# Will this change to a Trainium2 kernel pass its check?

The kernel runs 3 model parts in a row (vith, minicpm2, bitnet) on the 8 cores of one Trainium2 chip. It is written with Tile and Bass and kept as a source tree under src/, which a build step joins into one file. The check builds it, runs it in the instruction-level simulator with the race detector on, and compares the outputs with a reference. The source before the change passes.

## The change

~~~diff
--- a/src/bitnet/plan.py
+++ b/src/bitnet/plan.py
@@ -16,13 +16,13 @@
     Load("b_wu", "bitnet_w_up", "(p k) n -> p k n"),
 ]
 def plan(a):
-    a.buf("b_kn", (P, PAIRS // 4, 4, c.HD), BF16, "v_qkv", "v_ffnB")
+    a.buf("b_kn", (P, PAIRS // 4, 4, c.HD), BF16, "v_qkv", "m_ffnA2")
     a.buf("b_kT", (P, PAIRS, PAST), BF16, "v_out", "b_attn")
     a.buf("b_vn", (PAST, PAIRS, c.HD), BF16, "m_qkvB", "b_attn")
     a.buf("b_wqkv", (P, c.TILES, Q_OWN + 2 * KV_OWN), BF16, "m_qkvA", "b_qkv")
-    a.buf("b_wo", (P, c.TILES, Q_OWN), BF16, "m_ffnB", "b_out")
+    a.buf("b_wo", (P, c.TILES, Q_OWN), BF16, "m_ffnA", "b_out")
     a.buf("b_wg", (P, c.TILES, FF_OWN), BF16, "m_ffnB", "b_ffn")
-    a.buf("b_wu", (P, c.TILES, FF_OWN), BF16, "b_out", "b_ffn", over="v_hidden")
+    a.buf("b_wu", (P, c.TILES, FF_OWN), BF16, "b_attn", "b_ffn")
     a.buf("b_wd", (c.FF_P, CORES, c.FF_TILES, Q_OWN), BF16, "b_attn", "end")
     a.buf("b_rope", (P, P), BF16, "start", "b_attn")
     a.buf("b_gm", (c.T, Q_OWN), BF16, "start", "b_out")
--- a/src/common/down.py
+++ b/src/common/down.py
@@ -7,10 +7,9 @@
 def hidden(k, cfg, g, f):
     last = f == cfg.FF_TILES - 1
     return k.buf(f"{cfg.name}_last{g.name}")[:] if last else k.buf(f"{cfg.name}_hid{g.name}")[:, f, :]
-def partial(k, cfg, g, w, w_tile, part):
-    nc, tokens, hid = k.nc, g.tokens, [hidden(k, cfg, g, f) for f in range(cfg.FF_TILES)]
-    tiles = (*(k.buf(f"{cfg.name}_{n}{g.name}") for n in ("hid", "last")), w_tile, part)
-    for a in range(0, cfg.TILES, PAIR):
+def partial(k, name, moving, w, buffers, part):
+    nc, (rows, tokens), n = k.nc, moving[0].shape, part.shape[2]
+    for a in range(0, n, PAIR):
         bank, acc = k.banks.whole("mm", (P, PAIR, tokens))
         out = part[:, :, a : a + PAIR, :].rearrange("p s m t -> p m s t")
         moved = acc.rearrange("p m (s t) -> p m s t", s=CORES)
@@ -18,14 +17,18 @@
             groups = []
             for m in range(PAIR):
                 cols = slice((a + m) * P, (a + m + 1) * P)
-                groups.append((acc[:, m, :], [(w[: cfg.FF_P, f, cols], hid[f]) for f in range(cfg.FF_TILES)]))
+                groups.append((acc[:, m, :], [(w[:rows, i, cols], x) for i, x in enumerate(moving)]))
             if not a:
                 return accumulate_last(nc, groups)
             return [accumulate(nc, *g) for g in groups][-1]
         def move(on_dve):
             return nc.vector.tensor_copy(out, moved) if on_dve else nc.scalar.copy(out, moved)
-        k.pipeline.step("down", (bank, *tiles), fill, move)
+        k.pipeline.step(name, (bank, *buffers, part), fill, move)
         yield
+def project(k, cfg, g, w, w_tile, part):
+    moving = [hidden(k, cfg, g, f) for f in range(cfg.FF_TILES)]
+    buffers = [k.buf(f"{cfg.name}_{n}{g.name}") for n in ("hid", "last")]
+    yield from partial(k, "down", moving, w, (*buffers, w_tile), part)
 def folded(k, recv):
     tiles, mine = recv.shape[2], recv.shape[3]
     acc = k.bank("ac", (P, tiles, mine))
--- a/src/common/softmax.py
+++ b/src/common/softmax.py
@@ -21,7 +21,7 @@
         k.nc.tensor.transpose(ps[:, b, :], it.p[:, b * P : (b + 1) * P], k.buf("ident")[:])
     it.pT = k.scratch((P, 4, P), BF16, "pT", 2)
     k.copy(it.pT[:, : it.blocks, :], ps)
-def attend(k, cfg, chunks, blocks_of, scores, values, out_of, done):
+def attend(k, cfg, chunks, blocks_of, scores, values, out_of, done=lambda t: None):
     heads = cfg.HEADS
     items = [Item(t, h, blocks_of(t)) for t in chunks for h in range(heads)]
     rows = {t: Rows(k, cfg, out_of(t)) for t in chunks}
--- a/src/minicpm2/attention.py
+++ b/src/minicpm2/attention.py
@@ -1,6 +1,5 @@
 from src.common import softmax
-from src.common.dims import CORES, P
-from src.common.exchange import box, scatter_mix
+from src.common.dims import P
 from src.minicpm2.config import C as c
 def query(k, h):
     rows = slice(c.HD, P) if h == 1 else slice(0, c.HD)
@@ -15,9 +14,5 @@
         nc.tensor.matmul(ps[:, here], lhsT=k.buf("ident")[:], rhs=k.buf("causal")[:], start=False, stop=True)
     def out_of(t):
         return mix[:, t - g.first, :].rearrange("p (h e) -> p h e", h=c.HEADS)
-    def done(t):
-        if t == g.range[-1]:
-            out = box(k, f"{g.name}1", CORES, c.COLS)[: g.mine]
-            scatter_mix(k, out, mix[:])
-    yield from softmax.attend(k, c, g.range, lambda t: t + 1, scores, lambda it, b: k.buf("m_v")[:, b, :], out_of, done)
+    yield from softmax.attend(k, c, g.range, lambda t: t + 1, scores, lambda it, b: k.buf("m_v")[:, b, :], out_of)
 
--- a/src/minicpm2/config.py
+++ b/src/minicpm2/config.py
@@ -3,4 +3,5 @@
 TURNED = 32
 Q, K = C.COLS, C.HD
 IN_TILES = 10
+MIX_P, MIX_TILES = 96, Q // 96
 
--- a/src/minicpm2/ffn.py
+++ b/src/minicpm2/ffn.py
@@ -26,7 +26,7 @@
         yield
 def run(k, g):
     yield from up(k, g)
-    yield from down.partial(k, c, g, k.buf("m_wdown"), k.buf("m_wdown"), k.buf("m_part"))
+    yield from down.project(k, c, g, k.buf("m_wdown"), k.buf("m_wdown"), k.buf("m_part"))
 def send(k, g):
     scatter_tiles(k, arrived(k, g), k.buf("m_part")[:])
 def arrived(k, g):
--- a/src/minicpm2/out_proj.py
+++ b/src/minicpm2/out_proj.py
@@ -1,10 +1,25 @@
-from src.common import norms, residual, vectors
-from src.common.dims import CORES
-from src.common.exchange import box, tiles
+from src.common import down, norms, vectors
+from src.common.dims import BF16, CORES, P
+from src.common.exchange import box, scatter_tiles, tiles
+from src.common.residual import add_scaled
 from src.minicpm2.config import C as c
+from src.minicpm2.config import MIX_P, MIX_TILES
+def turn(k, g):
+    mix, out = k.buf(f"m_mix{g.name}"), k.buf(f"m_mixT{g.name}")
+    ps = k.bank("tr", (MIX_P, MIX_TILES, g.tokens), BF16)
+    for t in range(g.chunks):
+        for i in range(MIX_TILES):
+            k.nc.tensor.transpose(ps[:, i, t * P : (t + 1) * P], mix[:, t, i * MIX_P : (i + 1) * MIX_P], k.buf("ident")[:])
+    k.copy(out[:], ps)
 def project(k, g):
-    mix = box(k, f"{g.name}1", c.D)[: g.mine]
-    yield from residual.project(k, c, mix, [k.buf("m_wo0"), k.buf("m_wo1")], k.buf(f"m_mixT{g.name}"), k.buf(f"m_x{g.name}")[:], k.buf(f"m_x1{g.name}")[:])
+    turn(k, g)
+    yield
+    mixT, w, part = k.buf(f"m_mixT{g.name}"), k.buf("m_wo"), k.buf("m_sum")
+    yield from down.partial(k, "out", [mixT[:, i, :] for i in range(MIX_TILES)], w, (mixT, w), part)
+    scatter_tiles(k, box(k, f"{g.name}1", CORES, c.TILES, g.mine), part[:])
+def finish(k, g):
+    acc = down.folded(k, box(k, f"{g.name}1", CORES, c.TILES, g.mine))
+    add_scaled(k, k.buf(f"m_x1{g.name}")[:], acc, c.Y_SCALE, k.buf(f"m_x{g.name}")[:])
 def normalize(k, g):
     x1, h2 = k.buf(f"m_x1{g.name}")[:], k.buf(f"m_h2{g.name}")[:]
     k.nc.vector.tensor_mul(h2, x1, norms.over_tokens(vectors.cols(k, "minicpm2_g_m"), g.mine))
--- a/src/minicpm2/plan.py
+++ b/src/minicpm2/plan.py
@@ -3,16 +3,17 @@
 from src.common.groups import GROUPS
 from src.common.stream import Load
 from src.minicpm2.config import C as c
-from src.minicpm2.config import K, Q, TURNED
+from src.minicpm2.config import K, MIX_P, MIX_TILES, Q, TURNED
 ALL = ("core_a", "core_b", "hbm")
 SHARDS = {f"minicpm2_{n}": (None, ALL) for n in ("w_q", "w_k", "w_v", "w_gate", "w_up")}
-SHARDS["minicpm2_w_down"] = (ALL, None)
+SHARDS |= {f"minicpm2_{n}": (ALL, None) for n in ("w_o", "w_down")}
 VECTORS = [("minicpm2_g_a", c.TILES, P), ("minicpm2_g_m", c.TILES, P)]
 LOADS = [
     Load("m_wqkv", "minicpm2_w_q", cols=(0, Q)),
     Load("m_wqkv", "minicpm2_w_k", cols=(Q, Q + K)),
     Load("m_wqkv", "minicpm2_w_v", cols=(Q + K, Q + 2 * K)),
 ]
+OUT_LOADS = [Load("m_wo", "minicpm2_w_o", p=MIX_P)]
 DOWN_LOADS = [Load("m_wdown", "minicpm2_w_down", p=c.FF_P)]
 PHASES = {"A": ("v_ffnB", "m_qkvA", "m_qkvB", "m_ffnA", "m_ffnB"), "B": ("m_qkvA", "m_qkvB", "m_ffnA2", "b_attn", "b_out")}
 def plan(a):
@@ -21,9 +22,9 @@
     a.buf("m_perm", (P, P), BF16, "start", "m_qkvB")
     a.buf("m_sign", (P, 3), F32, "start", "v_attn")
     a.buf("m_wqkv", (P, c.TILES, Q + 2 * K), BF16, "v_qkv", "m_qkvB")
-    for half in range(2):
-        a.buf(f"m_wo{half}", (P, c.TILES // 2, c.D), BF16, "v_out", "m_ffnA2")
-    a.buf("m_wgu", (P, 2, c.TILES, c.FF_TILES * c.FF_P), BF16, "m_qkvA", "b_attn", over="v_hidden")
+    a.buf("m_wo", (MIX_P, MIX_TILES, c.D), BF16, "v_qkv", "m_ffnA2")
+    a.buf("m_sum", (P, CORES, c.TILES, GROUPS[0].mine), BF16, "m_qkvB", "m_ffnA2")
+    a.buf("m_wgu", (P, 2, c.TILES, c.FF_TILES * c.FF_P), BF16, "v_out", "b_attn")
     a.buf("m_wdown", (c.FF_P, c.FF_TILES, c.D), BF16, "v_ffnA", "b_out")
     a.buf("m_qA", (P, c.T), BF16, "m_qkvA", "m_qkvB")
     a.buf("m_qB", (c.HD, c.T), BF16, "m_qkvA", "m_qkvB")
@@ -35,16 +36,12 @@
         a.buf(f"m_x{g.name}", (P, c.TILES, n), BF16, arrive, "m_ffnA2")
         a.buf(f"m_h{g.name}", (P, c.TILES, n), BF16, arrive, attn)
         a.buf(f"m_mix{g.name}", (P, g.chunks, c.COLS), BF16, attn, out)
-        a.buf(f"m_mixT{g.name}", (P, c.TILES, n), BF16, out, out)
+        a.buf(f"m_mixT{g.name}", (MIX_P, MIX_TILES, g.tokens), BF16, out, out)
         a.buf(f"m_x1{g.name}", (P, c.TILES, n), F32, out, leave)
         a.buf(f"m_h2{g.name}", (P, c.TILES, n), BF16, out, ffn)
         down.plan(a, c, g, *{"A": ("m_ffnA", "m_ffnA"), "B": ("m_ffnB2", "b_out")}[g.name])
         a.buf(f"m_y{g.name}", (P, c.TILES, n), BF16, leave, "b_ffn")
         a.buf(f"m_rows{g.name}", (n, c.D + (1024 if g is GROUPS[0] else 0)), BF16, leave, "b_ffn")
-def load_out(k, stream, half):
-    tile, n = k.buf(f"m_wo{half}"), c.TILES // 2
-    src = k.ins["minicpm2_w_o"].rearrange("(p k) n -> p k n", p=P)[:, half * n : (half + 1) * n, :]
-    stream.fill(tile, [(tile[:], src)])
 def load_hidden(k, stream):
     tile = k.buf("m_wgu")
     copies = [(tile[:, i], k.ins[n].rearrange("(k p) n -> p k n", p=P)) for i, n in enumerate(("minicpm2_w_gate", "minicpm2_w_up"))]
--- a/src/schedule.py
+++ b/src/schedule.py
@@ -78,33 +78,29 @@
 WINDOWS = [
     900, *[430] * 7,
     *[350] * 3, *[300] * 4,
-    *[350] * 4, *[350] * 5, *[400] * 7,
+    *[400] * 3, *[280] * 4, *[250] * 7,
     500, 400, 400, 400, 700, 700, *[400] * 4, *[400] * 6, 0,
 ]
 def load_later(k, stream):
     issue = lambda loads: lambda: stream.issue(loads)
-    out = lambda half: lambda: m_plan.load_out(k, stream, half)
     hidden, values, down = (lambda f=f: f(k, stream) for f in (m_plan.load_hidden, b_cache.load_values, b_plan.load_down))
-    first, b = (out(0), out(1), hidden, issue(m_plan.DOWN_LOADS)), b_plan.LOADS
+    first, b = (hidden, issue(m_plan.DOWN_LOADS)), b_plan.LOADS
     stream.later(WINDOWS, *first, issue(b[:3]), values, issue(b[3:4]), issue(b[4:5]), issue(b[5:]), down)
 def vith_middle(k, stream):
     b_cache.load_keys(k, stream)
-    stream.issue(m_plan.LOADS)
+    stream.issue(m_plan.LOADS + m_plan.OUT_LOADS)
     load_later(k, stream)
-    run(v_attention.run(k))
+    run(weave(v_attention.run(k), *spread(v_ffn.fold_bias(k), 1)))
     stream.window()
     run(v_out_proj.project(k, A))
     run(weave(v_out_proj.normalize(k, A), *spread(v_out_proj.project(k, B), 1)))
     k.keys = b_cache.turn_keys(k)
-    fill = chain(call(v_ffn.fold_bias, k), limit(k.keys, 5))
-    run(weave(v_out_proj.normalize(k, B), *spread(fill, 1, times=3, count=2)))
-    keep_warm(k, 2)
+    run(weave(v_out_proj.normalize(k, B), *spread(limit(k.keys, 5), 1, times=3, count=2)))
 def vith_to_minicpm2(k, stream):
     scale = m_qkv.scale_weights(k)
     run(weave(v_ffn.run(k, A), *spread(stream.windows(7), 2), *spread(scale, 1, times=6, count=2)))
     first = chain(call(v_handover.finish, k, A), m_norm_in.run(k, A))
     run(weave(v_ffn.run(k, B), (5, first, 2), (6, first, 1), (7, first, 0)))
-    run(k.keys)
     run(weave(m_qkv.heads(k, A), *spread(stream.windows(3), 3)))
     v_handover.finish(k, B)
     second = m_norm_in.run(k, B)
@@ -112,16 +108,20 @@
     loads = stream.windows(4)
     run(weave(m_attention.run(k, A), (1, second, 1), (2, second, 0), *spread(loads, 4)))
 def minicpm2(k, stream):
-    project, norms = m_out_proj.project(k, A), m_out_proj.normalize(k, A)
-    project = weave(project, *spread(stream.windows(4), 1))
-    run(weave(m_qkv.heads(k, B), (2, chain(project, limit(norms, 1)), 0), (3, norms, 1), (4, norms, 0)))
-    ffn = m_ffn.run(k, A)
-    run(weave(m_attention.run(k, B), *spread(ffn, 3), *spread(stream.windows(5), 4)))
+    run(m_out_proj.project(k, A))
+    heads = weave(m_qkv.heads(k, B), *spread(stream.windows(3), 2))
+    run(limit(heads, 4))
+    norms, ffn = m_out_proj.normalize(k, A), m_ffn.run(k, A)
+    m_out_proj.finish(k, A)
+    run(limit(norms, 1), weave(heads, (1, norms, 0)))
+    run(weave(m_attention.run(k, B), *spread(ffn, 3), *spread(stream.windows(4), 5)))
+    run(limit(ffn, 2), m_out_proj.project(k, B))
     run(weave(ffn, *spread(stream.windows(7), 1)))
     m_ffn.send(k, A)
-    run(m_out_proj.project(k, B))
+    m_out_proj.finish(k, B)
     rows = chain(*(v_handover.turn_rows(k, g) for g in (A, B)))
     run(weave(m_out_proj.normalize(k, B), *spread(rows, 1, times=2, count=2)))
+    run(k.keys)
     run(b_norm_in.run(k))
 def minicpm2_to_bitnet(k, stream):
     ffn = m_ffn.run(k, B)
--- a/src/vith/ffn.py
+++ b/src/vith/ffn.py
@@ -12,6 +12,7 @@
     acc = k.bank("st", (P, n))
     for f in range(n):
         accumulate(nc, acc[:, f : f + 1], [(w[:, i, f * P : (f + 1) * P], b[:, i : i + 1]) for i in range(c.TILES)])
+        yield
     nc.vector.tensor_add(k.buf("v_bup")[:], acc, vectors.cols(k, "vith_b_up"))
 def up(k, g):
     nc, h = k.nc, box(k, f"{g.name}0", CORES, c.TILES, g.mine)
@@ -29,6 +30,6 @@
 def run(k, g):
     part = k.buf("v_part")
     yield from up(k, g)
-    yield from down.partial(k, c, g, plan.w_down(k), k.buf("v_hidden"), part)
+    yield from down.project(k, c, g, plan.w_down(k), k.buf("v_hidden"), part)
     scatter_tiles(k, box(k, f"{g.name}1", CORES, c.TILES, g.mine), part[:])
 
~~~

## Review

The change reorders loads, moves buffer lifetimes and replaces the minicpm2 output projection. exchange.py holds the wire. How are exchange boxes named, shaped, sent and waited for?

~~~text
$ cat -n src/common/exchange.py | sed -n '1,73p'
1	from dataclasses import dataclass
2	from src.common.dims import BF16, F32, P, WORLD
3	BOXES = {
4	    "A0": (P, 3072),
5	    "A1": (P, 3840),
6	    "B0": (P, 3072),
7	    "B1": (P, 3072),
8	    "X": (P, 320),
9	}
10	SCALES = {"A": 0, "B": 32}
11	FLOATS = {"scales": (64, 256), "sums": (8, 96)}
12	def plan(arena, first, last):
13	    for name, (p, cols) in BOXES.items():
14	        arena.buf(f"box_{name}", (p, cols), BF16, first, last)
15	    for name, shape in FLOATS.items():
16	        arena.buf(f"box_{name}", shape, F32, first, last)
17	@dataclass
18	class Move:
19	    out: object
20	    src: object
21	    how: dict
22	def gather(out, src, pattern):
23	    return Move(out, src, dict(repeat=pattern))
24	def scatter(out, src, pattern):
25	    return Move(out, src, dict(rearrange=pattern))
26	class Wire:
27	    def __init__(self, k, stack, sends, dram):
28	        self.dram = {name: k.nc.dram_tensor(name, list(shape), BF16) for name, shape in dram.items()}
29	        boxes = [k.buf(f"box_{name}")[:] for name in (*BOXES, *FLOATS)]
30	        whole = [t[tuple(slice(None) for _ in t.shape)] for t in self.dram.values()]
31	        self.cc = stack.enter_context(k.tc.collective(replica_groups=WORLD, shared_outs=[*boxes, *whole], sems=sends))
32	        self.sems = list(self.cc.sems)
33	    def take(self):
34	        return self.sems.pop(0)
35	    def begin(self, *moves):
36	        return self._add((self.take(), 0, []), moves)
37	    def finish(self, begun, *moves):
38	        sem, total, outs = self._add(begun, moves)
39	        self.cc.wait_inc(sem, total, acquire=outs)
40	    def send(self, *moves):
41	        self.finish(self.begin(*moves))
42	    def _add(self, begun, moves):
43	        sem, total, outs = begun
44	        for m in moves:
45	            total += self.cc.remote_dma_broadcast_einops(m.out, m.src, remote_sem=sem, **m.how)
46	        return sem, total, [*outs, *(m.out for m in moves)]
47	    @property
48	    def sent(self):
49	        return self.cc.last_trigger
50	def box(k, name, *dims):
51	    n, letters = 1, "abcd"[: len(dims)]
52	    for d in dims:
53	        n *= d
54	    v = k.buf(f"box_{name}")[:, :n]
55	    if len(dims) == 1:
56	        return v
57	    sizes = dict(zip(letters[:-1], dims))
58	    return v.rearrange(f"p ({' '.join(letters)}) -> p {' '.join(letters)}", **sizes)
59	def tiles(out, src):
60	    flat = src.rearrange("p m t -> p (m t)")
61	    return gather(out.rearrange("p r m t -> p r (m t)"), flat, "R p f -> S p R f")
62	def scale_row(k, group, n):
63	    at = SCALES[group]
64	    return k.buf("box_scales")[at : at + 1, : n * 8].rearrange("p (r m) -> p r m", m=n)
65	def scales(k, group, row):
66	    return gather(scale_row(k, group, row.shape[1]), row, "R p n -> S p R n")
67	def sums(k, row):
68	    return gather(k.buf("box_sums")[:], row, "R p n -> S (R p) n")
69	def scatter_tiles(k, out, src):
70	    flat = lambda t: t.rearrange("p r m t -> p r (m t)")
71	    k.wire.send(scatter(flat(out), flat(src), "R p S f -> S p R f"))
72	def scatter_mix(k, out, src):
73	    k.wire.send(scatter(out, src, "R (S j) t n -> S (t j) R n"))
~~~

Each box is one tile in every core; lines 35 to 40 give each send one semaphore with a running total. The change hands the projection to the shared down module. What do partial, folded and plan look like before the change?

~~~text
$ cat -n src/common/down.py | sed -n '1,33p'
1	from src.common.dims import BF16, CORES, P
2	from src.common.matmul import accumulate, accumulate_last, fold
3	PAIR = 2
4	def plan(arena, cfg, g, first, last):
5	    arena.buf(f"{cfg.name}_hid{g.name}", (cfg.FF_P, cfg.FF_TILES - 1, g.tokens), BF16, first, last)
6	    arena.buf(f"{cfg.name}_last{g.name}", (cfg.FF_P, g.tokens), BF16, first, last)
7	def hidden(k, cfg, g, f):
8	    last = f == cfg.FF_TILES - 1
9	    return k.buf(f"{cfg.name}_last{g.name}")[:] if last else k.buf(f"{cfg.name}_hid{g.name}")[:, f, :]
10	def partial(k, cfg, g, w, w_tile, part):
11	    nc, tokens, hid = k.nc, g.tokens, [hidden(k, cfg, g, f) for f in range(cfg.FF_TILES)]
12	    tiles = (*(k.buf(f"{cfg.name}_{n}{g.name}") for n in ("hid", "last")), w_tile, part)
13	    for a in range(0, cfg.TILES, PAIR):
14	        bank, acc = k.banks.whole("mm", (P, PAIR, tokens))
15	        out = part[:, :, a : a + PAIR, :].rearrange("p s m t -> p m s t")
16	        moved = acc.rearrange("p m (s t) -> p m s t", s=CORES)
17	        def fill():
18	            groups = []
19	            for m in range(PAIR):
20	                cols = slice((a + m) * P, (a + m + 1) * P)
21	                groups.append((acc[:, m, :], [(w[: cfg.FF_P, f, cols], hid[f]) for f in range(cfg.FF_TILES)]))
22	            if not a:
23	                return accumulate_last(nc, groups)
24	            return [accumulate(nc, *g) for g in groups][-1]
25	        def move(on_dve):
26	            return nc.vector.tensor_copy(out, moved) if on_dve else nc.scalar.copy(out, moved)
27	        k.pipeline.step("down", (bank, *tiles), fill, move)
28	        yield
29	def folded(k, recv):
30	    tiles, mine = recv.shape[2], recv.shape[3]
31	    acc = k.bank("ac", (P, tiles, mine))
32	    fold(k.nc, acc.rearrange("p m t -> p (m t)"), k.buf("ident")[:], [recv[:, r, :, :].rearrange("p m t -> p (m t)") for r in range(CORES)])
33	    return acc
~~~

down.partial uses banks.whole and pipeline.step. Which lines in src/common/groups.py define mine and tokens?

~~~text
$ grep -rnE . src/common/groups.py
1:from dataclasses import dataclass
2:from src.common.dims import CORES, OWN, P
3:@dataclass(frozen=True)
4:class Group:
5:    name: str
6:    first: int
7:    chunks: int
8:    @property
9:    def tokens(self):
10:        return self.chunks * P
11:    @property
12:    def mine(self):
13:        return self.chunks * OWN
14:    @property
15:    def cols(self):
16:        return slice(self.first * P, self.first * P + self.tokens)
17:    @property
18:    def range(self):
19:        return range(self.first, self.first + self.chunks)
20:A, B = Group("A", 0, 2), Group("B", 2, 2)
21:GROUPS = (A, B)
22:def group_of(t):
23:    return next(g for g in GROUPS if t in g.range)
24:def in_order(gathered, i, g):
25:    return gathered[:, :, i, :].rearrange("p r (t j) -> p t r j", t=g.chunks)
26:def by_owner(gathered, i):
27:    return gathered[:, :, i, :]
28:assert CORES * OWN == P
~~~

groups.py gives mine as chunks times OWN. The configs set the models. What numbers do they hold?

~~~text
$ grep -rnE 'Layer\(|C = |T=|D=|HD|HEADS|SCALE' src
src/minicpm2/handover.py:7:    add_scaled(k, k.buf(f"m_y{g.name}")[:], acc, c.Y_SCALE, k.buf(f"m_x1{g.name}")[:])
src/minicpm2/config.py:2:C = Layer("minicpm2", T=512, D=1536, HEADS=3, HD=64, FF_P=120, FF_TILES=4, EPS=1e-6, SCALE=0.125, Y_SCALE=0.194)
src/minicpm2/config.py:4:Q, K = C.COLS, C.HD
src/minicpm2/rope.py:10:    nc.vector.memset(s[:, 1:2], c.SCALE)
src/minicpm2/rope.py:11:    nc.vector.memset(s[: c.HD, 2:3], c.SCALE)
src/minicpm2/rope.py:12:    nc.vector.memset(s[c.HD :, 2:3], 1.0)
src/minicpm2/rope.py:33:        nc.tensor.matmul(other[:, i, :], lhsT=k.buf("m_perm")[:], rhs=raw[:, i, :], start=True, stop=True)
src/minicpm2/plan.py:29:    a.buf("m_qB", (c.HD, c.T), BF16, "m_qkvA", "m_qkvB")
src/minicpm2/plan.py:31:    a.buf("m_v", (P, CHUNKS, c.HD), BF16, "m_qkvA", "m_qkvB")
src/minicpm2/attention.py:6:    rows = slice(c.HD, P) if h == 1 else slice(0, c.HD)
src/minicpm2/attention.py:14:        nc.tensor.matmul(ps, lhsT=q[:, here], rhs=key[:, : (it.t + 1) * P], start=True, stop=False)
src/minicpm2/attention.py:15:        nc.tensor.matmul(ps[:, here], lhsT=k.buf("ident")[:], rhs=k.buf("causal")[:], start=False, stop=True)
src/minicpm2/attention.py:17:        return mix[:, t - g.first, :].rearrange("p (h e) -> p h e", h=c.HEADS)
src/minicpm2/qkv.py:28:    lo, hi, every = slice(0, c.HD), slice(c.HD, P), slice(0, P)
src/minicpm2/qkv.py:34:    acc = k.bank("mm", (c.HD, g.tokens))
src/minicpm2/qkv.py:36:    cols = k.scratch((c.HD, g.tokens), BF16, "pT", 2)
src/minicpm2/qkv.py:37:    nc.vector.tensor_mul(cols[:], acc, r[: c.HD, :])
src/minicpm2/qkv.py:38:    ps = k.bank("tr", (P, g.chunks, c.HD), BF16)
src/minicpm2/qkv.py:40:        nc.tensor.transpose(ps[:, t, :], cols[:, t * P : (t + 1) * P], k.buf("ident")[: c.HD, : c.HD])
src/common/layer.py:7:    HEADS: int
src/common/layer.py:8:    HD: int
src/common/layer.py:12:    SCALE: float
src/common/layer.py:13:    Y_SCALE: float = 1.0
src/common/layer.py:19:        return self.HEADS * self.HD
src/common/matmul.py:4:        inst = nc.tensor.matmul(out, lhsT=lhsT, rhs=rhs, start=i == 0, stop=i == last)
src/common/matmul.py:11:        inst = nc.tensor.matmul(out, lhsT=lhsT, rhs=rhs, start=at == 0, stop=i == n - 1, skip_group_check=True)
src/common/matmul.py:16:        nc.tensor.matmul(out, lhsT=lhsT, rhs=rhs, start=i == 0, stop=i == last)
src/common/matmul.py:22:        k.nc.tensor.matmul(out, lhsT=k.buf("ident")[:], rhs=k.buf("warm")[:], start=True, stop=True)
src/common/exchange.py:10:SCALES = {"A": 0, "B": 32}
src/common/exchange.py:63:    at = SCALES[group]
src/common/softmax.py:25:    heads = cfg.HEADS
src/common/softmax.py:48:        self.k, self.heads, self.hd, self.out = k, cfg.HEADS, cfg.HD, out
src/common/softmax.py:59:            nc.tensor.matmul(self.acc[:, it.h, :], lhsT=it.pT[:, b, :], rhs=values(it, b), start=b == 0, stop=b == it.blocks - 1)
src/common/norms.py:2:from src.common.exchange import SCALES, scale_row, scales
src/common/norms.py:26:    k.nc.tensor.matmul(ps, lhsT=column, rhs=k.buf("ident32")[:n, :n], start=True, stop=True)
src/common/norms.py:40:    nc.tensor.matmul(sums, lhsT=k.buf("ones32")[:], rhs=part[:], start=True, stop=True)
src/common/norms.py:45:    row, at = scale_row(k, g.name, g.mine), SCALES[g.name]
src/common/norms.py:49:    k.nc.tensor.matmul(out, lhsT=k.buf("ones32")[at : at + 1, :], rhs=row, start=True, stop=True)
src/common/norms.py:53:    row, at = scale_row(k, group, n).rearrange("p r m -> p (r m)")[:, :tokens], SCALES[group]
src/common/norms.py:55:    k.nc.tensor.matmul(out, lhsT=row, rhs=k.buf("ones32")[at : at + 1, :1], start=True, stop=True)
(97 lines in all)
~~~

config.py:2 gives D 1536, three heads of 64 and so COLS 192. The lifetimes of loaded tiles depend on when their loads are issued. How does stream.py cut loads into windows?

~~~text
$ cat -n src/common/stream.py | sed -n '1,80p'
1	from dataclasses import dataclass
2	from src.common.dims import P, size
3	RING = 8
4	FULL = (RING, 512 * 1024)
5	WINDOW = (6, 160 * 1024)
6	@dataclass
7	class Load:
8	    buf: str
9	    src: str
10	    layout: str = "(k p) n -> p k n"
11	    p: int = P
12	    cols: tuple = ()
13	class Stream:
14	    def __init__(self, k):
15	        self.k, self.n, self.at = k, 0, 0
16	        self.depth, self.piece = FULL
17	        self.sems = [k.tc.alloc_semaphore(f"stream{i}") for i in range(RING)]
18	        self.gate, self.open = k.tc.alloc_semaphore("gate"), 0
19	        self.todo, self.sizes, self.left = [], None, 0
20	    def later(self, kbs, *loads):
21	        self.depth, self.piece = WINDOW
22	        self.todo, self.sizes, self.next = list(loads), [kb * 1024 for kb in kbs], 0
23	        self.left = self.sizes[0]
24	    def window(self, n=1):
25	        for _ in range(n):
26	            with self.k.tc.tile_critical(name=f"window{self.open}", done={}):
27	                self.k.nc.tensor.nop().then_inc(self.gate, 1)
28	            self.open += 1
29	        while self.todo and self.next < self.open:
30	            self.todo.pop(0)()
31	    def windows(self, times):
32	        for _ in range(times):
33	            self.window()
34	            yield
35	    def fill(self, tile, copies):
36	        pieces = [(self._window_of(d), d, s) for dst, src in copies for d, s in split(dst, src, self.piece)]
37	        sync, self.n, opened = self.k.nc.sync, self.n + 1, 0
38	        sems = [self.sems[(self.at + i) % self.depth] for i in range(min(self.depth, len(pieces)))]
39	        self.at += len(pieces)
40	        done = {(s, 16 * len(range(j, len(pieces), self.depth))): [tile[:]] for j, s in enumerate(sems)}
41	        with self.k.tc.tile_critical(name=f"load{self.n}", done=done):
42	            for i, (window, dst, src) in enumerate(pieces):
43	                sem, turn = sems[i % self.depth], i // self.depth
44	                if turn:
45	                    sync.wait_ge(sem, 16 * turn)
46	                if window > opened:
47	                    sync.wait_ge(self.gate, window)
48	                    opened = window
49	                sync.dma_start(out=dst, in_=src).then_inc(sem, 16)
50	    def _window_of(self, dst):
51	        if self.sizes is None:
52	            return 0
53	        while self.left <= 0 and self.next + 1 < len(self.sizes):
54	            self.next += 1
55	            self.left += self.sizes[self.next]
56	        self.left -= total(dst)
57	        return self.next + 1
58	    def issue(self, loads):
59	        for buf in dict.fromkeys(load.buf for load in loads):
60	            tile, copies = self.k.buf(buf), []
61	            for load in (x for x in loads if x.buf == buf):
62	                src = self.k.ins[load.src].rearrange(load.layout, p=load.p)
63	                a, b = load.cols or (0, src.shape[2])
64	                copies.append((tile[: load.p, :, a:b], src))
65	            self.fill(tile, copies)
66	def total(v):
67	    n = size(v.dtype)
68	    for d in v.shape:
69	        n *= d
70	    return n
71	def split(dst, src, most):
72	    k, n = dst.shape[1], -(-total(dst) // most)
73	    step = max(1, k // n)
74	    whole = [(dst[:, i : min(i + step, k)], src[:, i : min(i + step, k)]) for i in range(0, k, step)]
75	    parts = -(-n // k)
76	    if parts == 1 or len(dst.shape) != 3:
77	        return whole
78	    wide = -(-dst.shape[2] // parts)
79	    return [(d[:, :, a : a + wide], s[:, :, a : a + wide]) for d, s in whole for a in range(0, dst.shape[2], wide)]
80	def burst(k, name, tile, copies, engine):
~~~

stream.py:46-48 waits for a count of PE nops before the first piece of a later window. The bitnet buffers that moved start with its plan. Which LOADS slices name b_wqkv, b_wo, b_wg and b_wu, and how does load_down place b_wd?

~~~text
$ cat -n src/bitnet/plan.py | sed -n '1,51p'
1	from src.bitnet.config import C as c
2	from src.bitnet.config import FF_LAST, FF_OWN, IN_TILES, KV, KV_OWN, PAIRS, PAST, Q_OWN, SEQ
3	from src.common.dims import BF16, CORES, F32, OWN, P
4	from src.common.stream import Load
5	ALL = ("core_a", "core_b", "hbm")
6	SHARDS = {f"bitnet_{n}": (None, ALL) for n in ("w_q", "w_k", "w_v", "w_o", "w_gate", "w_up", "w_down")}
7	SHARDS |= {f"bitnet_{n}": (ALL, None, None, None) for n in ("k_past", "v_past")}
8	SHARDS["bitnet_g_m"] = (ALL,)
9	VECTORS = [("bitnet_g_a", c.TILES, P)]
10	LOADS = [
11	    Load("b_wqkv", "bitnet_w_q", cols=(0, Q_OWN)),
12	    Load("b_wqkv", "bitnet_w_k", cols=(Q_OWN, Q_OWN + KV_OWN)),
13	    Load("b_wqkv", "bitnet_w_v", cols=(Q_OWN + KV_OWN, Q_OWN + 2 * KV_OWN)),
14	    Load("b_wo", "bitnet_w_o"),
15	    Load("b_wg", "bitnet_w_gate", "(p k) n -> p k n"),
16	    Load("b_wu", "bitnet_w_up", "(p k) n -> p k n"),
17	]
18	def plan(a):
19	    a.buf("b_kn", (P, PAIRS // 4, 4, c.HD), BF16, "v_qkv", "v_ffnB")
20	    a.buf("b_kT", (P, PAIRS, PAST), BF16, "v_out", "b_attn")
21	    a.buf("b_vn", (PAST, PAIRS, c.HD), BF16, "m_qkvB", "b_attn")
22	    a.buf("b_wqkv", (P, c.TILES, Q_OWN + 2 * KV_OWN), BF16, "m_qkvA", "b_qkv")
23	    a.buf("b_wo", (P, c.TILES, Q_OWN), BF16, "m_ffnB", "b_out")
24	    a.buf("b_wg", (P, c.TILES, FF_OWN), BF16, "m_ffnB", "b_ffn")
25	    a.buf("b_wu", (P, c.TILES, FF_OWN), BF16, "b_out", "b_ffn", over="v_hidden")
26	    a.buf("b_wd", (c.FF_P, CORES, c.FF_TILES, Q_OWN), BF16, "b_attn", "end")
27	    a.buf("b_rope", (P, P), BF16, "start", "b_attn")
28	    a.buf("b_gm", (c.T, Q_OWN), BF16, "start", "b_out")
29	    a.buf("b_rms", (P, c.T), F32, "b_out", "b_ffn")
30	    a.buf("b_rms_diag", (c.T, c.T), F32, "b_out", "b_ffn")
31	    a.buf("b_cs_row", (2, P), BF16, "start", "v_attn")
32	    a.buf("b_cs", (P, 2), F32, "start", "v_attn")
33	    a.buf("b_h", (P, IN_TILES, OWN), BF16, "m_ffnB", "b_qkv")
34	    a.buf("b_hT", (P, IN_TILES, c.T), BF16, "m_ffnB", "b_qkv")
35	    a.buf("b_qkv", (c.T, Q_OWN + 2 * KV_OWN), BF16, "m_ffnB", "b_attn")
36	    a.buf("b_cols", (P, c.HEADS + 2 * KV, SEQ), BF16, "b_attn", "b_attn")
37	    a.buf("b_turned", (P, c.HEADS + KV, SEQ), BF16, "b_attn", "b_attn")
38	    a.buf("b_mix", (P, c.HEADS, SEQ), BF16, "b_attn", "b_out")
39	    a.buf("b_mixT", (P, c.HEADS, c.T), BF16, "b_out", "b_out")
40	    a.buf("b_x1", (c.T, Q_OWN), F32, "b_out", "end")
41	    a.buf("b_x1h", (c.T, Q_OWN), BF16, "b_out", "b_ffn")
42	    a.buf("b_ssq", (c.T, 1), F32, "b_out", "b_ffn")
43	    a.buf("b_h2T", (P, c.TILES, c.T), BF16, "b_out", "b_ffn")
44	    a.buf("b_hid", (c.FF_P, c.FF_TILES, c.T), BF16, "b_ffn", "end")
45	    a.buf("b_y2", (c.T, Q_OWN), BF16, "end", "end")
46	def load_down(k, stream):
47	    tile, full = k.buf("b_wd"), c.FF_P * (c.FF_TILES - 1)
48	    rows = k.ins["bitnet_w_down"].rearrange("(r l) n -> r l n", r=CORES)
49	    copies = [(tile[:, :, f, :], rows[:, f * c.FF_P : (f + 1) * c.FF_P, :].rearrange("r p n -> p r n")) for f in range(c.FF_TILES - 1)]
50	    copies.append((tile[:FF_LAST, :, c.FF_TILES - 1, :], rows[:, full:, :].rearrange("r p n -> p r n")))
51	    stream.fill(tile, copies)
~~~

m_wgu is 24 pieces of 120 KiB and m_wdown 12. What are the sizes of the bitnet weights?

~~~text
$ cat -n src/bitnet/config.py | sed -n '1,13p'
1	from src.common.dims import CORES
2	from src.common.layer import Layer
3	C = Layer("bitnet", T=96, D=2560, HEADS=20, HD=128, FF_P=128, FF_TILES=4, EPS=1e-6, SCALE=0.088388348)
4	IN_TILES = 12
5	KV = 5
6	GROUP = C.HEADS // KV
7	SEQ = C.T // CORES
8	PAST = 128
9	PAIRS = SEQ * KV
10	Q_OWN, KV_OWN = C.D // CORES, KV * C.HD // CORES
11	FF_OWN = 3456 // CORES
12	FF_LAST = FF_OWN - 3 * C.FF_P
13	SENDERS = C.T // 16
~~~

The up pass of the minicpm2 ffn reads box A0 or B0, by group, and m_wgu. How does it read them?

~~~text
$ cat -n src/minicpm2/ffn.py | sed -n '1,33p'
1	from src.common import down, norms
2	from src.common.dims import ACT, ALU, CORES, F32, P
3	from src.common.exchange import box, scatter_tiles
4	from src.common.groups import by_owner
5	from src.common.matmul import accumulate
6	from src.minicpm2.config import C as c
7	def up(k, g):
8	    nc, h, w = k.nc, box(k, f"{g.name}0", CORES, c.TILES, g.mine), k.buf("m_wgu")
9	    both = k.scratch((P, g.tokens), F32, "norm_both", 2)
10	    for f in range(c.FF_TILES):
11	        cols = slice(f * c.FF_P, (f + 1) * c.FF_P)
12	        gate, rise = (k.bank("mm", (c.FF_P, g.tokens)) for _ in range(2))
13	        accumulate(nc, gate, [(w[:, 0, m, cols], by_owner(h, m)) for m in range(c.TILES)])
14	        if f == 0:
15	            r = norms.rows_of(k, g)
16	            nc.vector.scalar_tensor_tensor(both[:], r, 0.5, r, ALU.mult, ALU.mult)
17	        pair = k.scratch((P, 2, g.tokens), F32, "row32", 3)
18	        t, s = pair[: c.FF_P, 0, :], pair[: c.FF_P, 1, :]
19	        nc.vector.tensor_mul(t, gate, r[: c.FF_P, :])
20	        nc.scalar.activation(t, t, ACT.Tanh, scale=0.5)
21	        nc.vector.tensor_mul(s, gate, both[: c.FF_P, :])
22	        nc.vector.scalar_tensor_tensor(s, t, 1.0, s, ALU.add, ALU.mult)
23	        yield
24	        accumulate(nc, rise, [(w[:, 1, m, cols], by_owner(h, m)) for m in range(c.TILES)])
25	        nc.vector.tensor_mul(down.hidden(k, c, g, f), s, rise)
26	        yield
27	def run(k, g):
28	    yield from up(k, g)
29	    yield from down.partial(k, c, g, k.buf("m_wdown"), k.buf("m_wdown"), k.buf("m_part"))
30	def send(k, g):
31	    scatter_tiles(k, arrived(k, g), k.buf("m_part")[:])
32	def arrived(k, g):
33	    return box(k, "A1", CORES, c.TILES, g.mine)
~~~

New windows 23 to 29 end at 10230 KiB; b_wo ends at 10240 KiB with its last piece in window 29, so stream.py:29 issues b_wg there, before phase m_ffnB. What does Tile do when tiles with given offsets overlap?

~~~text
$ grep -rnE 'overlap|offset=|explicit offset|release' docs
(library or docs, not printed)
~~~

The hits point to docs/trainium-docs/programming-models/02-tile.md lines 48 to 61: hand-placed tiles may overlap and Tile adds waits to the first write. What happens there when the older tile is still used afterwards?

~~~text
$ cat -n docs/trainium-docs/programming-models/02-tile.md | sed -n '46,76p'
(library or docs, not printed)
~~~

By line 48 of the Tile page, where tiles placed with offset= overlap, the first write to one waits until every tile that was written before it on the same bytes has been used for the last time. The new turn copies mix columns in chunk order, while down.partial splits columns as owner-major. Do the heads produce tokens in natural order rather than owner order?

~~~text
$ cat -n src/minicpm2/qkv.py | sed -n '1,41p'
1	from src.common import norms, vectors
2	from src.common.dims import BF16, CORES, P
3	from src.common.exchange import box
4	from src.common.groups import in_order
5	from src.common.matmul import accumulate, accumulate_by
6	from src.minicpm2 import rope
7	from src.minicpm2.config import IN_TILES as n
8	from src.minicpm2.config import C as c
9	from src.minicpm2.config import K, Q
10	def scale_weights(k):
11	    w, gain = k.buf("m_wqkv"), vectors.cols(k, "minicpm2_g_a")
12	    for m in range(c.TILES):
13	        k.nc.vector.tensor_scalar_mul(w[:, m, :], w[:, m, :], gain[:, m : m + 1])
14	        yield
15	def rows_in(k, g, m):
16	    return in_order(box(k, f"{g.name}0", CORES, n, g.mine), m % n, g)
17	def heads(k, g):
18	    nc, w, kk = k.nc, k.buf("m_wqkv"), k.buf("m_kk")
19	    acc = k.bank("mm", (P, 2, g.tokens))
20	    for i in (1, 0):
21	        accumulate(nc, acc[:, i, :], [(w[:, m, i * P : (i + 1) * P], rows_in(k, g, m)) for m in range(c.TILES)])
22	        if i:
23	            r = norms.rows_of(k, g, ordered=True)
24	        yield
25	    raw = k.scratch((P, 2, g.tokens), BF16, "pT", 2)
26	    nc.vector.tensor_mul(raw[:], acc, norms.over_tiles(r, 2))
27	    yield from values(k, g, r)
28	    lo, hi, every = slice(0, c.HD), slice(c.HD, P), slice(0, P)
29	    outs = [(1, hi, kk[hi, g.cols]), (1, lo, k.buf("m_qB")[:, g.cols]), (0, every, k.buf("m_qA")[:, g.cols])]
30	    yield from rope.turn(k, raw[:], g, outs)
31	    nc.scalar.copy(kk[lo, g.cols], kk[hi, g.cols])
32	def values(k, g, r):
33	    nc, w = k.nc, k.buf("m_wqkv")
34	    acc = k.bank("mm", (c.HD, g.tokens))
35	    yield from accumulate_by(nc, acc, [(w[:, m, Q + K :], rows_in(k, g, m)) for m in range(c.TILES)], c.TILES // 2)
36	    cols = k.scratch((c.HD, g.tokens), BF16, "pT", 2)
37	    nc.vector.tensor_mul(cols[:], acc, r[: c.HD, :])
38	    ps = k.bank("tr", (P, g.chunks, c.HD), BF16)
39	    for t in range(g.chunks):
40	        nc.tensor.transpose(ps[:, t, :], cols[:, t * P : (t + 1) * P], k.buf("ident")[: c.HD, : c.HD])
41	    nc.scalar.copy(k.buf("m_v")[:, g.first : g.first + g.chunks, :], ps)
~~~

qkv.py:16 reads rows through in_order. The residual m_x belongs to tokens that its core owns. What are OWN and CORES?

~~~text
$ cat -n src/common/dims.py | sed -n '1,14p'
1	from concourse import mybir
2	P = 128
3	CORES = 8
4	WORLD = [list(range(CORES))]
5	F32 = mybir.dt.float32
6	BF16 = mybir.dt.bfloat16
7	ALU = mybir.AluOpType
8	ACT = mybir.ActivationFunctionType
9	AX = mybir.AxisListType
10	CHUNKS = 4
11	OWN = 16
12	BANK_F32 = 512
13	def size(dtype):
14	    return 4 if dtype == F32 else 2
~~~

dims.py gives OWN 16, CORES 8. So columns enter mixT chunk-major, while the send cuts them into runs of 32. Does the run end with wrong values?

## Verdict

1. The change replaces scatter_mix and residual.project by a partial product per core, a scatter of sums, and a fold. It also moves loads and buffers.
2. Token order. qkv.py:16 and groups.py:24-25 put heads in order t, r, j, so mix row p of chunk t belongs to core p//16. Before, exchange.py:73 scattered with "R (S j) t n -> S (t j) R n", giving core S the tokens t*128+16S+j.
3. Now turn writes chunk t at columns t*128 onward. partial splits columns "(s t)" with s=8, so core s gets columns 32s to 32s+31: core 0 gets tokens 0-31 instead of 0-15 and 128-143. The ffn avoids this with by_owner (ffn.py:13). finish adds these sums to m_x of other tokens. This fires.
4. Windows: the new list has 46 windows, the old one 48. b_wo ends at 10240 KiB, its last piece in window 29 (9980 to 10230), so b_wg is issued before m_ffnB; by 02-tile.md line 48 its first write waits for the last use of those overlapped tiles that were written before it. Only the sync queue should wait: likely no cycle.
5. Open: the solved offsets, so memory fit. Weighed lower than 3.

Forecast: wrong values.

## The check

~~~text
tile_stack_vith_minicpm2_bitnet.py: 49 modules, 1749 lines
Relative error of output 0 in the simulator: 3.502e-03
Relative error of output 1 in the simulator: 8.248e-02
Relative error of output 2 in the simulator: 1.427e-01
E   AssertionError: relative error 8.247948e-02 > 2e-2 in output 1
E   assert 0.08247947729269671 < 0.02
1 failed
~~~

## Finding the cause

The run ended with wrong values: output 0 is close, outputs 1 and 2 are off. Output 2 could follow from output 1 or be a second fault. From what does bitnet's norm_in take its input?

~~~text
$ cat -n src/bitnet/norm_in.py | sed -n '1,31p'
1	from src.bitnet.config import C as c
2	from src.bitnet.config import IN_TILES as n
3	from src.bitnet.config import Q_OWN, SENDERS
4	from src.common import down, norms
5	from src.common.dims import CORES, OWN, P
6	from src.common.exchange import box, scales, scatter, tiles
7	from src.common.groups import A
8	from src.common.residual import add_scaled
9	from src.minicpm2 import ffn
10	from src.minicpm2.config import C as M
11	def run(k):
12	    h, x1 = k.buf("b_h")[:], k.buf("m_x1A")[:]
13	    acc = down.folded(k, ffn.arrived(k, A))
14	    add_scaled(k, h, acc[:, :, :OWN], M.Y_SCALE, x1[:, :, :OWN])
15	    begun = k.wire.begin(tiles(box(k, "A0", CORES, n, OWN), h))
16	    sq = norms.square(k, h)
17	    add_scaled(k, k.buf("m_yA")[:], acc, M.Y_SCALE, x1)
18	    yield
19	    r = norms.inverse_rms(k, sq, [m % n for m in range(c.TILES)], c.EPS)
20	    yield
21	    k.wire.finish(begun, scales(k, "A", norms.turn(k, r)))
22	def send_rows(k):
23	    rows, d = k.buf("m_rowsA")[:OWN, :], n * P
24	    k.nc.gpsimd.tensor_copy(rows[:, d:], rows[:, : c.D - d])
25	    k.wire.send(scatter(box(k, "X", Q_OWN), rows, "R j (S n) -> S (R j) n"))
26	def in_order(k):
27	    src = box(k, "A0", CORES, n, OWN)[:, :SENDERS, :, :].rearrange("p r m j -> p m r j")
28	    out = k.buf("b_hT")[:].rearrange("p m (r j) -> p m r j", j=OWN)
29	    half = n // 2
30	    k.nc.vector.tensor_copy(out[:, :half], src[:, :half])
31	    k.nc.scalar.copy(out[:, half:], src[:, half:])
~~~

The patch belongs in turn of the changed projection. What are its exact lines now, and is CORES imported there?

~~~text
$ cat -n src/minicpm2/out_proj.py | sed -n '1,27p'
1	from src.common import down, norms, vectors
2	from src.common.dims import BF16, CORES, P
3	from src.common.exchange import box, scatter_tiles, tiles
4	from src.common.residual import add_scaled
5	from src.minicpm2.config import C as c
6	from src.minicpm2.config import MIX_P, MIX_TILES
7	def turn(k, g):
8	    mix, out = k.buf(f"m_mix{g.name}"), k.buf(f"m_mixT{g.name}")
9	    ps = k.bank("tr", (MIX_P, MIX_TILES, g.tokens), BF16)
10	    for t in range(g.chunks):
11	        for i in range(MIX_TILES):
12	            k.nc.tensor.transpose(ps[:, i, t * P : (t + 1) * P], mix[:, t, i * MIX_P : (i + 1) * MIX_P], k.buf("ident")[:])
13	    k.copy(out[:], ps)
14	def project(k, g):
15	    turn(k, g)
16	    yield
17	    mixT, w, part = k.buf(f"m_mixT{g.name}"), k.buf("m_wo"), k.buf("m_sum")
18	    yield from down.partial(k, "out", [mixT[:, i, :] for i in range(MIX_TILES)], w, (mixT, w), part)
19	    scatter_tiles(k, box(k, f"{g.name}1", CORES, c.TILES, g.mine), part[:])
20	def finish(k, g):
21	    acc = down.folded(k, box(k, f"{g.name}1", CORES, c.TILES, g.mine))
22	    add_scaled(k, k.buf(f"m_x1{g.name}")[:], acc, c.Y_SCALE, k.buf(f"m_x{g.name}")[:])
23	def normalize(k, g):
24	    x1, h2 = k.buf(f"m_x1{g.name}")[:], k.buf(f"m_h2{g.name}")[:]
25	    k.nc.vector.tensor_mul(h2, x1, norms.over_tokens(vectors.cols(k, "minicpm2_g_m"), g.mine))
26	    begun = k.wire.begin(tiles(box(k, f"{g.name}0", CORES, c.TILES, g.mine), h2))
27	    yield from norms.follow(k, begun, g.name, norms.square(k, x1), range(c.TILES), c.EPS)
~~~

norm_in.py:12-15 answers it: bitnet's h comes from m_x1A and the folded ffn sums, so output 2 can follow from output 1. out_proj.py:13 is the plain copy and CORES is imported. Does reordering the columns there cure both outputs?

The check names output 1 with relative error 8.248e-02 against a limit of 2e-2; output 2 is off too, likely because norm_in.py:12-15 builds its input from m_x1A. turn in src/minicpm2/out_proj.py (lines 10 to 13) stores the transposed mix with token columns as chunk, owner, j. down.partial splits them with "p m (s t)", s=8, so owner s is sent columns 32s to 32s+31. Its tokens are 16s to 16s+15 of each of the two chunks, since the old scatter_mix used "R (S j) t n -> S (t j) R n". finish at lines 20 to 22 then adds attention sums of other tokens to m_x. The changed line is the plain k.copy at line 13, which lacks the owner-major order that by_owner gives the ffn.

~~~diff
--- a/src/minicpm2/out_proj.py
+++ b/src/minicpm2/out_proj.py
@@ -10,7 +10,9 @@
     for t in range(g.chunks):
         for i in range(MIX_TILES):
             k.nc.tensor.transpose(ps[:, i, t * P : (t + 1) * P], mix[:, t, i * MIX_P : (i + 1) * MIX_P], k.buf("ident")[:])
-    k.copy(out[:], ps)
+    for i in range(MIX_TILES):
+        owned = out[:, i, :].rearrange("p (r t j) -> p t r j", r=CORES, t=g.chunks)
+        k.copy(owned, ps[:, i, :].rearrange("p (t r j) -> p t r j", t=g.chunks, r=CORES))
 def project(k, g):
     turn(k, g)
     yield
~~~

The check should pass: the mixT columns become owner, chunk, j, each core receives the partial sums of its own 32 tokens, and outputs 1 and 2 should fall below 2e-2. Output 0 should stay near 3.5e-03. The two copies per group replace one and likely leave the order of waits without a cycle.

~~~text
tile_stack_vith_minicpm2_bitnet.py: 49 modules, 1751 lines
Relative error of output 0 in the simulator: 3.502e-03
Relative error of output 1 in the simulator: 3.964e-03
Relative error of output 2 in the simulator: 6.576e-03
1 passed
~~~

## Why

In the changed src/minicpm2/out_proj.py, turn copied the transposed mix into m_mixT with token columns ordered chunk, owner, token. down.partial then split those columns owner first, so core s was sent the sums of columns 32s to 32s+31 of each group. The residual m_x that finish adds holds, on core s, tokens 16s to 16s+15 of each of the group's two chunks. The check failed with relative error 8.248e-02 in output 1 and 1.427e-01 in output 2. The patch changed only that copy, to owner, chunk, token; the check then passed with 3.964e-03 and 6.576e-03, which isolates the column order as the cause. In these runs, partial sums split by core held where their token columns stood owner first, and output 1 failed where the columns of m_mixT stood chunk first.

Read before the verdict: src/common/exchange.py:1-73, src/common/down.py:1-33, src/common/stream.py:1-80, src/bitnet/plan.py:1-51, src/bitnet/config.py:1-13, src/minicpm2/ffn.py:1-33, docs/trainium-docs/programming-models/02-tile.md:46-76, src/minicpm2/qkv.py:1-41, src/common/dims.py:1-14.
